# Will this change to a Trainium2 kernel pass its check?

The kernel runs 3 model parts in a row (electra, cnx2, lstm) on the 8 cores of one Trainium2 chip. It is written with Tile and Bass and kept as a source tree under src/, which a build step joins into one file. The check builds it, runs it in the instruction-level simulator with the race detector on, and compares the outputs with a reference. The source before the change passes.

## The change

~~~diff
--- a/src/cnx2/ffn.py
+++ b/src/cnx2/ffn.py
@@ -8,10 +8,10 @@
 def up(env, s, b):
     nc, a, pe, act, dve, pool = env.nc, env.arena, s.pe, s.act, s.dve, s.pool
     s.need(nc.tensor, f"c_wup{b}")
-    for k in range(KT):
+    for k in range(KT if b == 0 else 0):
         heat(env, s.take((k // 2, k % 2)), 1)
     ps = [s.take(bank)[:, PAD:PAD + POS] for bank in UP]
-    heat(env, a.banks[3][:, 0, :], 4)
+    heat(env, a.banks[3][:, 0, :], 0 if b == 0 else 3)
     hall = [a[f"c_hall{h}"][:].rearrange("p r (k t) -> p r k t", k=HK) for h in range(2)]
     def part(m, h):
         for i in range(HK):
--- a/src/common/heat.py
+++ b/src/common/heat.py
@@ -1,5 +1,5 @@
 def heat(env, bank, n):
-    nc, a = env.nc, env.arena
+    nc, a, mm = env.nc, env.arena, None
     for _ in range(n):
         mm = nc.tensor.matmul(bank, lhsT=a["ones"][:], rhs=a["heat"][:], start=True, stop=True)
     return mm
--- a/src/electra/rows.py
+++ b/src/electra/rows.py
@@ -7,7 +7,7 @@
 from src.electra.config import D, EPS, HEADS, KEEP
 Act = mybir.ActivationFunctionType
 HALF = D // 2
-def between(env, s):
+def between(env, s, loads):
     nc, a, vec, x1, pool = env.nc, env.arena, env.arena["e_vec"], env.arena["e_x1"], s.pool
     columns.turn(env, s, "e_stage", 16, (0, 1), "col_a")
     edge_masks(env, s)
@@ -15,6 +15,7 @@
     s.note("e_x1", (pool, pool(nc.gpsimd.tensor_tensor(out=x1[:], in0=a["e_res"][:], in1=vec[:, 0, :], op=Op.add))))
     pool(nc.gpsimd.tensor_tensor(out=a["e_bias"][:], in0=vec[:, 2, :], in1=vec[:, 3, :], op=Op.add))
     s.done(pool, pool.n, "e_res", "e_bias")
+    env.stream.issue_pool(s, loads)
     prepare.cols(env, s, 0, (0, 1))
     prepare.diagonals(env, s, 0, 0, 3)
 def normalize(env, s, parts, residual):
--- a/src/lstm/layer.py
+++ b/src/lstm/layer.py
@@ -1,12 +1,13 @@
+from src.common.heat import heat
 from src.lstm import prepare, rows
-from src.lstm.config import GROUP, STEPS
+from src.lstm.config import GROUP, SLOTS, STEPS
 from src.lstm.post import Post
 from src.lstm.recur import Recurrence
 PLAN = {
-    4: ["0.project"], 5: ["0.share_x", "0.stats"], 6: ["0.turn"], 8: ["1.project"], 9: ["1.share_x", "1.stats"], 10: ["1.turn"], 11: ["0.up"],
+    4: ["0.project"], 5: ["0.share_x", "0.stats"], 6: ["0.turn"], 7: ["0.up"], 8: ["0.down", "1.project"], 9: ["0.share_parts", "1.share_x", "1.stats"],
+    10: ["0.total", "1.turn"], 11: ["0.share_out", "1.up"],
 }
-TAIL = ["2.project", "0.down", "2.share_x", "0.share_parts", "1.up", "2.stats", "2.turn", "1.down", "1.share_parts", "2.up", "0.total", "2.down", "2.share_parts",
-        "0.share_out", "1.total", "1.share_out", "2.total", "2.share_out"]
+TAIL = ["2.project", "2.share_x", "1.down", "1.share_parts", "2.stats", "2.turn", "2.up", "1.total", "2.down", "2.share_parts", "1.share_out", "2.total", "2.share_out"]
 SENDS = ("share_x", "share_parts", "share_out")
 def run(env, s):
     posts, rec = [Post(env, s, g) for g in range(3)], Recurrence(env, s)
@@ -43,8 +44,12 @@
     rec.cell(i)
     if i + 1 < STEPS:
         rec.bias(i + 1)
-        rec.gates_x(i + 1)
+        rec.gates_x(i + 1, range(0, 8))
     rec.share(i)
+    if i + 1 < STEPS:
+        rec.gates_x(i + 1, range(8, SLOTS))
+    if i < 4 or i in (5, 9):
+        heat(env, s.take((3, 0)), 4)
     for name in names:
         if name.split(".")[1] not in SENDS:
             stage(posts, name)
@@ -52,8 +57,8 @@
         rows.turn(env, s, i)
     if i in (1, 2, 7):
         posts[{1: 0, 2: 1, 7: 2}[i]].residual()
-    if i == 3:
+    if i == 1:
         prepare.mlp_bias(env, s)
-    if i in (3, 5, 7):
-        prepare.mlp_gain(env, s, range(2 * (i - 3), 2 * (i - 1)))
+    if i in (2, 3, 4, 5):
+        prepare.mlp_gain(env, s, range(3 * (i - 2), 3 * (i - 1)))
 
--- a/src/lstm/loads.py
+++ b/src/lstm/loads.py
@@ -12,8 +12,8 @@
 def w_in(env):
     src = env.ins["lstm_w_in"].rearrange("(k p) (g u) -> p k g u", p=128, g=4)[:, :, :, bass.ds(env.pid["sp"] * UNITS, UNITS)]
     return [Load("l_win", env.arena["l_win"][:, 6 * h:6 * h + 6, g, :], src[:, 6 * h:6 * h + 6, g, :]) for g in range(4) for h in range(2)]
-def w_back(env):
-    src = env.ins["lstm_w_back"].rearrange("(r s q) (g u) -> s g r q u", r=8, s=SLOTS, q=16, g=4)[:, :, :, :, bass.ds(env.pid["sp"] * UNITS, UNITS)]
+def w_back(env, queue="sp"):
+    src = env.ins["lstm_w_back"].rearrange("(r s q) (g u) -> s g r q u", r=8, s=SLOTS, q=16, g=4)[:, :, :, :, bass.ds(env.pid[queue] * UNITS, UNITS)]
     return [Load("l_wback", env.arena["l_wback"][:, s, g, :], src[s, g]) for s in range(SLOTS) for g in range(4)]
 def mlp_small(env):
     a, ins = env.arena, env.ins
--- a/src/lstm/recur.py
+++ b/src/lstm/recur.py
@@ -13,23 +13,23 @@
         return self.env.arena.banks[0][:, i % 2, 0:G]
     def gates(self, i, lhs, w, slots, start=False, stop=False):
         ps = self.bank(i)
-        for c in range(slots):
+        for c in slots:
             for j in range(CT):
                 mm = self.env.nc.tensor.matmul(ps[BATCH * j:BATCH * j + BATCH, :].rearrange("p (g v) -> p g v", g=4), lhsT=lhs(c),
-                                               rhs=w(c)[:, :, V * j:V * j + V], start=start and c == 0, stop=stop and c == slots - 1)
+                                               rhs=w(c)[:, :, V * j:V * j + V], start=start and c == 0, stop=stop and c == SLOTS - 1)
         return mm
     def bias(self, i):
         a = self.env.arena
         self.s.take((0, i % 2))
-        return self.gates(i, lambda c: a["part"][:], lambda c: a["l_bin"][:], 1, start=True)
-    def gates_x(self, i, stop=False):
+        return self.gates(i, lambda c: a["part"][:], lambda c: a["l_bin"][:], [0], start=True)
+    def gates_x(self, i, slots=range(SLOTS), stop=False):
         a = self.env.arena
-        return self.gates(i, lambda c: a["y1t"][:, c % 6, BATCH * i:BATCH * i + BATCH], lambda c: a["l_win"][:, c, :, :], SLOTS, stop=stop)
+        return self.gates(i, lambda c: a["y1t"][:, c % 6, BATCH * i:BATCH * i + BATCH], lambda c: a["l_win"][:, c, :, :], slots, stop=stop)
     def gates_h(self, i, stop=True):
         a, nc = self.env.arena, self.env.nc
         if i in self.arrived:
             self.mails[(i - 1) % 2].arrived.hold(nc.tensor, self.arrived[i])
-        mm = self.gates(i, lambda c: a["l_hT"][:, i, BATCH * c:BATCH * c + BATCH], lambda c: a["l_wback"][:, weight_slot(c), :, :], SLOTS, stop=stop)
+        mm = self.gates(i, lambda c: a["l_hT"][:, i, BATCH * c:BATCH * c + BATCH], lambda c: a["l_wback"][:, weight_slot(c), :, :], range(SLOTS), stop=stop)
         self.ready = self.s.pe(mm) if stop else None
     def cell(self, i):
         env, s, nc, a = self.env, self.s, self.env.nc, self.env.arena
--- a/src/schedule.py
+++ b/src/schedule.py
@@ -28,8 +28,8 @@
     issue(s, eloads.second(env) + mixed(wide[0:5], thin[0:10]))
     qkv.run(env, s)
     attend.run(env, s)
-    rows.between(env, s)
-    issue(s, eloads.third(env) + cloads.weights(env, 0) + mixed(cloads.weights(env, 1), thin[10:16]) + mixed(wide[5:], thin[16:]) + lloads.initial(env),
+    rows.between(env, s, lloads.w_back(env, "pool")[10:28])
+    issue(s, eloads.third(env) + cloads.weights(env, 0) + mixed(cloads.weights(env, 1), thin[28:34]) + mixed(wide[5:], thin[34:]) + lloads.initial(env),
           gate=s.board["e_mixR"][0])
     marks = rows.mix_out(env, s)
     hid = ffn.up(env, s, marks)
~~~

## Review

How are thin and wide built in src/schedule.py, and where did the w_back loads stand before the change moved the slice 10:28 of them to the pool queue?

~~~text
$ cat -n src/schedule.py | sed -n '1,80p'
1	from src.cnx2 import layer as cnx2
2	from src.cnx2 import loads as cloads
3	from src.cnx2 import prepare as cprep
4	from src.common import columns, constants, exchange
5	from src.common.lines import section
6	from src.common.map import place
7	from src.electra import attend, ffn, leave, qkv, rows
8	from src.electra import loads as eloads
9	from src.lstm import layer as lstm
10	from src.lstm import loads as lloads
11	from src.lstm import prepare
12	from src.lstm import rows as lrows
13	def mixed(wide, thin):
14	    n, out = -(-len(thin) // len(wide)), []
15	    for i, load in enumerate(wide):
16	        out += [load, *thin[n * i:n * i + n]]
17	    return out
18	def electra(env, s):
19	    issue = env.stream.issue
20	    x, small = eloads.first(env)
21	    issue(s, x)
22	    issue(s, small, queue=env.nc.scalar)
23	    constants.build(env, s, 3072)
24	    exchange.hello(env, s)
25	    env.read_core_index()
26	    env.stream.issue_pool(s, eloads.rows(env), columns.loads(env, "e_stage", eloads.vectors(env)), cloads.small(env, 0), cloads.small(env, 1), lloads.state(env))
27	    wide, thin = lloads.w_in(env), lloads.w_back(env)
28	    issue(s, eloads.second(env) + mixed(wide[0:5], thin[0:10]))
29	    qkv.run(env, s)
30	    attend.run(env, s)
31	    rows.between(env, s)
32	    issue(s, eloads.third(env) + cloads.weights(env, 0) + mixed(cloads.weights(env, 1), thin[10:16]) + mixed(wide[5:], thin[16:]) + lloads.initial(env),
33	          gate=s.board["e_mixR"][0])
34	    marks = rows.mix_out(env, s)
35	    hid = ffn.up(env, s, marks)
36	    cprep.cols(env, s, 1, (2, 0))
37	    prepare.initial(env, s, (2, 1))
38	    cprep.diagonals(env, s, 0, 3, 7)
39	    leave.turn(env, s, ffn.down(env, s, hid))
40	    return lloads.mlp_small(env) + lloads.mlp(env)
41	def run(env):
42	    place(env.arena)
43	    constants.identity(env)
44	    with section(env, "main") as s:
45	        left = electra(env, s)
46	        cnx2.run(env, s, left)
47	        posts = lstm.run(env, s)
48	        banks = [b[:] for b in env.arena.banks]
49	        for line in (s.pe, s.act, s.dve):
50	            s.done(line, line.n, *banks)
51	    leave.store(env)
52	    lrows.store(env)
53	    for p in posts:
54	        p.store()
~~~

Where is issue_pool defined and called, and which lines take part in the load stream and the pid table keyed by queue?

~~~text
$ grep -rnE 'issue_pool|env\.pid|\.pid\b|stream' src
src/electra/rows.py:14:    env.stream.hold(nc.gpsimd, "e_res", "e_vec")
src/electra/rows.py:37:    env.stream.hold(nc.tensor, "e_wo")
src/electra/ffn.py:32:    env.stream.hold(nc.tensor, "e_brow", "e_wup")
src/electra/ffn.py:54:    env.stream.hold(nc.tensor, "e_wdown")
src/electra/loads.py:2:from src.common.stream import Load
src/electra/loads.py:19:    a, ins, pid = env.arena, env.ins, env.pid["sp"]
src/electra/qkv.py:9:    pe, act, dve, hold = s.pe, s.act, s.dve, env.stream.hold
src/cnx2/layer.py:11:        env.stream.issue(s, [loads.pop(0) for _ in range(min(n, len(loads)))], gate=(mail.arrived, mail.arrived.n))
src/cnx2/ffn.py:47:    env.stream.hold(nc.tensor, f"c_wdown{b}")
src/cnx2/prepare.py:20:    env.stream.hold(nc.tensor, f"c_wup{b}")
src/cnx2/loads.py:2:from src.common.stream import Load
src/schedule.py:19:    issue = env.stream.issue
src/schedule.py:26:    env.stream.issue_pool(s, eloads.rows(env), columns.loads(env, "e_stage", eloads.vectors(env)), cloads.small(env, 0), cloads.small(env, 1), lloads.state(env))
src/common/stream.py:20:    def issue_pool(self, s, *groups):
src/common/constants.py:28:    m = s.pool(env.nc.gpsimd.tensor_copy(out=env.arena["edge"][:], in_=env.arena["edges"][:, bass.ds(env.pid["pool"], 2)]))
src/common/columns.py:2:from src.common.stream import Load
src/common/columns.py:13:    env.stream.hold(nc.tensor, stage)
src/common/env.py:3:from src.common.stream import Stream
src/common/env.py:11:        self.stream = Stream(self)
src/common/env.py:13:        self.pid = {}
src/common/env.py:15:        self.pid = {"sp": self.nc.sync.partition_id(), "pool": self.nc.gpsimd.partition_id()}
src/lstm/layer.py:28:        env.stream.hold(nc.tensor, "l_bin", "l_win", "l_wback")
src/lstm/prepare.py:6:    env.stream.hold(nc.gpsimd, "l_h0")
src/lstm/prepare.py:18:    env.stream.hold(nc.vector, "l_c0")
src/lstm/prepare.py:26:    env.stream.hold(nc.tensor, "l_wmup")
src/lstm/post.py:28:        src = a["l_y1r"][:, g, bass.ds(self.env.pid["pool"] % 4 * UNITS, UNITS)]
src/lstm/post.py:30:        self.env.stream.hold(self.nc.gpsimd, "l_bo")
src/lstm/post.py:39:        self.env.stream.hold(nc.tensor, "l_wo")
src/lstm/post.py:50:        self.env.stream.hold(nc.gpsimd, "l_bmd")
src/lstm/post.py:115:        self.env.stream.hold(nc.tensor, "l_wmdown")
src/lstm/loads.py:3:from src.common.stream import Load
src/lstm/loads.py:6:    a, ins, u0 = env.arena, env.ins, env.pid["pool"] * UNITS
src/lstm/loads.py:10:    a, b_in = env.arena, env.ins["lstm_b_in"].rearrange("(g u) -> g u", g=4)[:, bass.ds(env.pid["sp"] * UNITS, UNITS)]
src/lstm/loads.py:13:    src = env.ins["lstm_w_in"].rearrange("(k p) (g u) -> p k g u", p=128, g=4)[:, :, :, bass.ds(env.pid["sp"] * UNITS, UNITS)]
src/lstm/loads.py:16:    src = env.ins["lstm_w_back"].rearrange("(r s q) (g u) -> s g r q u", r=8, s=SLOTS, q=16, g=4)[:, :, :, :, bass.ds(env.pid["sp"] * UNITS, UNITS)]
~~~

The search places issue_pool at src/common/stream.py line 20, with holders of l_wback at src/lstm/layer.py line 28; schedule.py shows the new pool loads issued after attend. How does a load issue pick its semaphore, its count and its gate?

~~~text
$ cat -n src/common/stream.py | sed -n '1,70p'
1	RING = 12
2	LOADED = 16
3	class Load:
4	    def __init__(self, name, dst, src):
5	        self.name, self.dst, self.src = name, dst, src
6	class Stream:
7	    def __init__(self, env):
8	        self.env, self.at, self.own, self.here = env, 0, 0, {}
9	        self.ring = [env.tc.alloc_semaphore(f"load{i}") for i in range(RING)]
10	    def issue(self, s, loads, queue=None, gate=None):
11	        eng = queue or self.env.nc.sync
12	        if gate and loads:
13	            gate[0].hold(eng, gate[1])
14	        for load in loads:
15	            slot, turn = self.at % RING, self.at // RING
16	            self.at += 1
17	            if turn:
18	                eng.wait_ge(self.ring[slot], LOADED * turn)
19	            self.start(s, eng, load, self.ring[slot], LOADED * (turn + 1))
20	    def issue_pool(self, s, *groups):
21	        for group in groups:
22	            self.own += 1
23	            sem = self.env.tc.alloc_semaphore(f"pload{self.own}")
24	            for load in group:
25	                self.start(s, self.env.nc.gpsimd, load, sem, LOADED * len(group))
26	    def start(self, s, eng, load, sem, count):
27	        eng.dma_start(out=load.dst, in_=load.src).then_inc(sem, LOADED)
28	        self.here.setdefault(load.name, {})[sem.num] = (sem, count)
29	        s.done_at.setdefault((sem, count), []).append(self.env.arena[load.name][:])
30	    def hold(self, engine, *names, first=None):
31	        for name in names:
32	            for sem, count in [*self.here[name].values()][:first]:
33	                engine.wait_ge(sem, count)
~~~

The search in src/ showed no memory placement for the tiles; schedule.py line 42 calls place from src/common/map.py. Where in the arena does src/common/map.py stack the groups of tiles?

~~~text
$ grep -rnE . src/common/map.py
1:from src.cnx2 import plan as cnx2
2:from src.common import constants
3:from src.electra import plan as electra
4:from src.lstm import plan as lstm
5:def place(a):
6:    small = a.stack(0, constants.PLAN + cnx2.CONSTS + cnx2.SHARED + lstm.CONSTS)
7:    weights = a.stack(small, electra.WEIGHTS)
8:    assert a.stack(small, lstm.MLP + lstm.POST_ROWS) <= weights
9:    kept = a.stack(weights, electra.KEPT + cnx2.MAIL + cnx2.KEPT)
10:    state = a.stack(kept, lstm.STATE)
11:    bridge = a.stack(state, electra.CONSTS + electra.BRIDGE)
12:    work = max(a.stack(bridge, electra.FRONT), a.stack(bridge, electra.BACK), a.stack(state, cnx2.WORK))
13:    cweights = a.stack(work, cnx2.WEIGHTS)
14:    assert a.stack(work, lstm.POST) <= cweights
15:    end = a.stack(cweights, lstm.RECUR)
16:    print("arena:", a.base, small, weights, kept, state, bridge, work, cweights, end)
~~~

The change alters PLAN, TAIL and the per-step order in src/lstm/layer.py. How do run and step in that file place stages, turns and preparations?

~~~text
$ cat -n src/lstm/layer.py | sed -n '1,60p'
1	from src.lstm import prepare, rows
2	from src.lstm.config import GROUP, STEPS
3	from src.lstm.post import Post
4	from src.lstm.recur import Recurrence
5	PLAN = {
6	    4: ["0.project"], 5: ["0.share_x", "0.stats"], 6: ["0.turn"], 8: ["1.project"], 9: ["1.share_x", "1.stats"], 10: ["1.turn"], 11: ["0.up"],
7	}
8	TAIL = ["2.project", "0.down", "2.share_x", "0.share_parts", "1.up", "2.stats", "2.turn", "1.down", "1.share_parts", "2.up", "0.total", "2.down", "2.share_parts",
9	        "0.share_out", "1.total", "1.share_out", "2.total", "2.share_out"]
10	SENDS = ("share_x", "share_parts", "share_out")
11	def run(env, s):
12	    posts, rec = [Post(env, s, g) for g in range(3)], Recurrence(env, s)
13	    rows.gather(env, s)
14	    for i in range(STEPS):
15	        step(env, s, rec, posts, i)
16	    rec.close()
17	    rec.mails[(STEPS - 1) % 2].arrived.hold(env.nc.vector, rec.arrived[STEPS])
18	    posts[2].keep(STEPS - 1)
19	    for name in TAIL:
20	        stage(posts, name)
21	    return posts
22	def stage(posts, name):
23	    g, what = name.split(".")
24	    getattr(posts[int(g)], what)()
25	def step(env, s, rec, posts, i):
26	    nc, names = env.nc, PLAN.get(i, [])
27	    if i == 0:
28	        env.stream.hold(nc.tensor, "l_bin", "l_win", "l_wback")
29	        s.need(nc.tensor, "part", "l_start")
30	        rec.bias(0)
31	        rec.gates_h(0, stop=False)
32	        s.need(nc.tensor, "y1t_first")
33	        rec.ready = s.pe(rec.gates_x(0, stop=True))
34	        s.need(nc.tensor, "y1t")
35	    else:
36	        rec.gates_h(i)
37	        for e in (nc.vector, nc.gpsimd):
38	            rec.mails[(i - 1) % 2].arrived.hold(e, rec.arrived[i])
39	        posts[(i - 1) // GROUP].keep(i - 1)
40	    for name in names:
41	        if name.split(".")[1] in SENDS:
42	            stage(posts, name)
43	    rec.cell(i)
44	    if i + 1 < STEPS:
45	        rec.bias(i + 1)
46	        rec.gates_x(i + 1)
47	    rec.share(i)
48	    for name in names:
49	        if name.split(".")[1] not in SENDS:
50	            stage(posts, name)
51	    if i in (0, 1, 2):
52	        rows.turn(env, s, i)
53	    if i in (1, 2, 7):
54	        posts[{1: 0, 2: 1, 7: 2}[i]].residual()
55	    if i == 3:
56	        prepare.mlp_bias(env, s)
57	    if i in (3, 5, 7):
58	        prepare.mlp_gain(env, s, range(2 * (i - 3), 2 * (i - 1)))
~~~

Pool loads wait on no gate (stream.py lines 20 to 25); before the change all l_wback loads from index 10 on stood behind the e_mixR gate, the first ten in an issue without a gate; map.py stacks RECUR after cweights. Which tiles and sizes are in the lstm plan, l_wback among them?

~~~text
$ grep -rnE . src/lstm/plan.py
1:from src.common.arena import BF16, F32
2:from src.lstm.config import BATCH, CT, H, MID, ROWS, SLOTS, STEPS, UNITS, V
3:RECUR = [("l_win", (128, SLOTS, 4, UNITS), BF16), ("l_wback", (128, SLOTS, 4, UNITS), BF16)]
4:MLP = [("l_wmup", (128, SLOTS, MID), BF16), ("l_wmdown", (128, 3, H), BF16), ("l_wo", (128, SLOTS, UNITS), BF16)]
5:CONSTS = [
6:    ("l_bin", (128, 4, UNITS), BF16), ("l_bo", (128, UNITS), BF16), ("l_bmd", (128, UNITS), BF16), ("l_stage", (27, 128), BF16),
7:    ("l_col", (128, 27), F32), ("l_colb", (128, 27), BF16), ("l_bmup", (128, 3), F32),
8:]
9:STATE = [
10:    ("l_h0", (BATCH, H), BF16), ("l_h0p", (BATCH, H), BF16), ("l_c0", (128, V), BF16), ("l_hT", (128, STEPS + 1, SLOTS * BATCH), BF16),
11:    ("l_if", (128, 2, 2 * V), F32), ("l_o", (128, 2, V), F32), ("l_gc", (128, 2 * V), F32), ("l_m", (128, 2 * V), F32), ("l_tc", (128, V), F32),
12:    ("l_h", (128, V), BF16), ("l_hs", (V, 2, 128), BF16),
13:]
14:POST_ROWS = [
15:    ("l_y1r", (128, 3, 768), BF16), ("l_tr", (128, SLOTS, ROWS), BF16), ("l_xall", (128, 2, 8, UNITS), BF16), ("l_nT", (128, 2, SLOTS, ROWS), BF16),
16:]
17:POST = [
18:    ("l_xres", (128, 2, UNITS), F32), ("l_xo", (128, 3, UNITS), F32), ("l_xs", (128, UNITS), BF16),
19:    ("l_stats", (128, 24), F32), ("l_mv", (128, 2, 8), F32), ("l_nx", (128, H), BF16),
20:    ("l_hid", (128, 3, ROWS), BF16), ("l_psend", (128, H), BF16), ("l_precv", (128, 3, 8, UNITS), BF16),
21:    ("l_own", (128, UNITS), BF16), ("l_out", (128, 3, 8, UNITS), BF16),
22:]
~~~

The order of PLAN and TAIL now runs down and project of two groups close together. Which banks, tiles and waits do the stages in src/lstm/post.py use, from the first line to stats?

~~~text
$ cat -n src/lstm/post.py | sed -n '1,75p'
1	from concourse import bass, mybir
2	from concourse.alu_op_type import AluOpType as Op
3	from src.common import norm
4	from src.common.arena import BF16
5	from src.common.exchange import Mail
6	from src.lstm.config import BATCH, EPS, H, ROWS, SLOTS, UNITS, weight_slot
7	Act = mybir.ActivationFunctionType
8	class Post:
9	    def __init__(self, env, s, g):
10	        self.env, self.s, self.g, self.a, self.nc = env, s, g, env.arena, env.nc
11	        self.x_mail, self.p_mail, self.o_mail = (Mail(env, f"l_{n}{g}") for n in ("x", "p", "o"))
12	    def note(self, key, line, m):
13	        self.s.note(f"{key}{self.g}", (line, m))
14	    def need(self, engine, *keys):
15	        self.s.need(engine, *(f"{key}{self.g}" for key in keys))
16	    def sent_before(self, key, engine):
17	        if self.g:
18	            self.s.need(engine, f"{key}{self.g - 1}")
19	    def keep(self, step):
20	        a, i = self.a, step % 4
21	        if i == 0 and self.g:
22	            self.s.need(self.nc.vector, f"l_tr_read{self.g - 1}")
23	        src = a["l_hT"][:, step + 1, :].rearrange("p (c b) -> p c b", b=BATCH)
24	        self.note("kept", self.s.dve, self.s.dve(self.nc.vector.tensor_copy(out=a["l_tr"][:, :, BATCH * i:BATCH * i + BATCH], in_=src)))
25	        self.s.done(self.s.dve, self.s.dve.n, "l_tr", "l_hT")
26	    def residual(self):
27	        a, g = self.a, self.g
28	        src = a["l_y1r"][:, g, bass.ds(self.env.pid["pool"] % 4 * UNITS, UNITS)]
29	        self.s.need(self.nc.gpsimd, f"l_y1r{g}")
30	        self.env.stream.hold(self.nc.gpsimd, "l_bo")
31	        if g == 2:
32	            self.s.need(self.nc.gpsimd, "x_sent0")
33	        self.note("xres", self.s.pool, self.s.pool(self.nc.gpsimd.tensor_tensor(out=a["l_xres"][:, g % 2, :], in0=src, in1=a["l_bo"][:], op=Op.add)))
34	        self.s.done(self.s.pool, self.s.pool.n, "l_y1r", "l_bo", "l_xres")
35	    def project(self):
36	        a, nc, s, g = self.a, self.nc, self.s, self.g
37	        ps, xo = s.take((2, 0))[:, 0:UNITS], a["l_xo"][:, g, :]
38	        self.need(nc.tensor, "kept")
39	        self.env.stream.hold(nc.tensor, "l_wo")
40	        for c in range(SLOTS):
41	            mm = nc.tensor.matmul(ps, lhsT=a["l_tr"][:, c, :], rhs=a["l_wo"][:, weight_slot(c), :], start=c == 0, stop=c == SLOTS - 1)
42	        m = s.pe(mm)
43	        s.pe.hold(nc.vector, m)
44	        self.note("l_tr_read", s.pe, m)
45	        self.need(nc.vector, "xres")
46	        x = s.dve(nc.vector.tensor_tensor(out=xo, in0=ps, in1=a["l_xres"][:, g % 2, :], op=Op.add))
47	        s.give((2, 0), s.dve, x)
48	        s.dve.hold(nc.gpsimd, x)
49	        self.sent_before("x_sent", nc.gpsimd)
50	        self.env.stream.hold(nc.gpsimd, "l_bmd")
51	        c = s.pool(nc.gpsimd.tensor_copy(out=a["l_xs"][:], in_=xo))
52	        self.note("xs", s.pool, c)
53	        s.pool.hold(nc.gpsimd, c)
54	        self.note("xo", s.pool, s.pool(nc.gpsimd.tensor_tensor(out=xo, in0=xo, in1=a["l_bmd"][:], op=Op.add)))
55	        s.done(s.pe, m, "l_tr", "l_wo")
56	        s.done(s.dve, x, "l_xres", "l_xo")
57	        s.done(s.pool, s.pool.n, "l_xo", "l_xs", "l_bmd")
58	    def share_x(self):
59	        self.need(self.nc.gpsimd, "xs")
60	        m = self.x_mail.send(self.env, self.a["l_xall"][:, self.g % 2, :, :], self.a["l_xs"][:], "repeat", "R p f -> S p R f")
61	        self.note("xall", self.x_mail.arrived, m)
62	        self.s.done(self.x_mail.arrived, m, "l_xall")
63	        self.note("x_sent", self.x_mail.sent, self.x_mail.sent.n)
64	        self.s.done(self.x_mail.sent, self.x_mail.sent.n, "l_xs")
65	    def stats(self):
66	        a, nc, s = self.a, self.nc, self.s
67	        x, mv = a["l_xall"][:, self.g % 2, :, :].rearrange("p r f -> p (r f)"), a["l_mv"][:, self.g % 2, :]
68	        self.need(nc.vector, "xall")
69	        for i in range(3):
70	            norm.row_chunk_stats(self.env, s, a["l_stats"][:], i, x[:, 512 * i:512 * i + 512])
71	        m = norm.row_scale(self.env, s, a["l_stats"][:], 3, mv, EPS, root="pool")
72	        self.note("scale", s.pool, m)
73	        s.done(s.dve, s.dve.n, "l_xall", "l_stats", "l_mv")
74	        s.done(s.pool, m, "l_mv", "half")
75	    def turn(self):
~~~

Which banks, tiles and waits do the stages that follow stats use, in lines 76 to 155 of post.py?

~~~text
$ cat -n src/lstm/post.py | sed -n '76,155p'
76	        a, nc, s = self.a, self.nc, self.s
77	        x, mv = a["l_xall"][:, self.g % 2, :, :].rearrange("p r f -> p (r f)"), a["l_mv"][:, self.g % 2, :]
78	        self.need(nc.vector, "scale")
79	        for h in range(2):
80	            m = norm.row_normal(self.env, s, a["l_nx"][:, 768 * h:768 * h + 768], x[:, 768 * h:768 * h + 768], mv)
81	            s.dve.hold(nc.tensor, m)
82	            ps = s.take((2, h)).bitcast(BF16)
83	            for c in range(6):
84	                mm = nc.tensor.transpose(ps[:, 128 * c:128 * c + 128], a["l_nx"][:, 768 * h + 128 * c:768 * h + 128 * c + 128], a["ident"][:])
85	            m = s.pe(mm)
86	            out, src = a["l_nT"][:, self.g % 2, 6 * h:6 * h + 6, :], ps[:, 0:768].rearrange("p (c r) -> p c r", c=6)
87	            if h == 0:
88	                s.pe.hold(nc.scalar, m)
89	                self.note("nT0_", s.act, s.act(nc.scalar.activation(out, src, Act.Copy)))
90	                s.give((2, 0), s.act, s.act.n)
91	            else:
92	                s.pe.hold(nc.vector, m)
93	                self.note("nT1_", s.dve, s.dve(nc.vector.tensor_copy(out=out, in_=src)))
94	                s.give((2, 1), s.dve, s.dve.n)
95	        s.done(s.pe, s.pe.n, "l_nx", "ident")
96	        s.done(s.act, s.act.n, "l_nT")
97	        s.done(s.dve, s.dve.n, "l_nT", "l_nx", "l_mv", "l_xall")
98	    def up(self, ms=range(3)):
99	        a, nc, s = self.a, self.nc, self.s
100	        self.need(nc.tensor, "nT0_", "nT1_")
101	        s.need(nc.tensor, "l_wmup")
102	        s.need(nc.scalar, "l_bmup")
103	        for m in ms:
104	            ps = s.take((3, 0))[:, ROWS * m:ROWS * m + ROWS]
105	            for k in range(SLOTS):
106	                mm = nc.tensor.matmul(ps, lhsT=a["l_wmup"][:, k, 128 * m:128 * m + 128], rhs=a["l_nT"][:, self.g % 2, k, :], start=k == 0, stop=k == SLOTS - 1)
107	            s.pe.hold(nc.scalar, s.pe(mm))
108	            self.note("hid", s.act, s.act(nc.scalar.activation(a["l_hid"][:, m, :], ps, Act.Relu, bias=a["l_bmup"][:, m:m + 1])))
109	            s.give((3, 0), s.act, s.act.n)
110	        s.done(s.pe, s.pe.n, "l_nT", "l_wmup")
111	        s.done(s.act, s.act.n, "l_hid", "l_bmup")
112	    def down(self, ns=range(3)):
113	        a, nc, s = self.a, self.nc, self.s
114	        self.need(nc.tensor, "hid")
115	        self.env.stream.hold(nc.tensor, "l_wmdown")
116	        for e in (nc.scalar, nc.vector):
117	            self.sent_before("p_sent", e)
118	        for n in ns:
119	            bank = ((3, 1), (2, 0), (2, 1))[n]
120	            ps = s.take(bank)
121	            for m in range(3):
122	                mm = nc.tensor.matmul(ps, lhsT=a["l_hid"][:, m, :], rhs=a["l_wmdown"][:, m, 512 * n:512 * n + 512], start=m == 0, stop=m == 2)
123	            m = s.pe(mm)
124	            out = a["l_psend"][:, 512 * n:512 * n + 512]
125	            if n == 1:
126	                s.pe.hold(nc.scalar, m)
127	                self.note(f"part{n}_", s.act, s.act(nc.scalar.activation(out, ps, Act.Copy)))
128	                s.give(bank, s.act, s.act.n)
129	            else:
130	                s.pe.hold(nc.vector, m)
131	                self.note(f"part{n}_", s.dve, s.dve(nc.vector.tensor_copy(out=out, in_=ps)))
132	                s.give(bank, s.dve, s.dve.n)
133	        s.done(s.pe, s.pe.n, "l_hid", "l_wmdown")
134	        s.done(s.act, s.act.n, "l_psend")
135	        s.done(s.dve, s.dve.n, "l_psend")
136	    def share_parts(self):
137	        for n in range(3):
138	            self.need(self.nc.gpsimd, f"part{n}_")
139	        m = self.p_mail.send(self.env, self.a["l_precv"][:, self.g, :, :], self.a["l_psend"][:], "rearrange", "R p (S f) -> S p R f")
140	        self.note("precv", self.p_mail.arrived, m)
141	        self.s.done(self.p_mail.arrived, m, "l_precv")
142	        self.note("p_sent", self.p_mail.sent, self.p_mail.sent.n)
143	        self.s.done(self.p_mail.sent, self.p_mail.sent.n, "l_psend")
144	    def total(self):
145	        a, nc, s, g = self.a, self.nc, self.s, self.g
146	        ps = s.take((3, 0))[:, 0:UNITS]
147	        self.need(nc.tensor, "precv")
148	        for r in range(8):
149	            mm = nc.tensor.matmul(ps, lhsT=a["ident"][:], rhs=a["l_precv"][:, g, r, :], start=r == 0, stop=r == 7)
150	        m = s.pe(mm)
151	        s.pe.hold(nc.vector, m)
152	        self.need(nc.vector, "xo")
153	        self.sent_before("o_sent", nc.vector)
154	        self.note("own", s.dve, s.dve(nc.vector.tensor_tensor(out=a["l_own"][:], in0=ps, in1=a["l_xo"][:, g, :], op=Op.add)))
155	        s.give((3, 0), s.dve, s.dve.n)
~~~

The points to check so far: heat on bank 3 half 0, mlp bias against gain order, early down and total stages, ungated pool loads. What do take, give, need, hold and done guarantee?

~~~text
$ cat -n src/common/lines.py | sed -n '1,80p'
1	from contextlib import contextmanager
2	class Line:
3	    def __init__(self, tc, name, step=1, fresh=False):
4	        self.sem, self.step, self.n, self.name = tc.alloc_semaphore(name, fresh=fresh), step, 0, name
5	    def __call__(self, inst):
6	        inst.then_inc(self.sem, self.step)
7	        self.n += self.step
8	        return self.n
9	    def hold(self, engine, mark):
10	        engine.wait_ge(self.sem, mark)
11	class Section:
12	    def __init__(self, env, done):
13	        self.env, self.done_at, self.board, self.credit = env, done, {}, {}
14	        self.pe, self.act, self.dve, self.pool = env.lines
15	    def done(self, line, mark, *names):
16	        whole = [self.env.arena[n][:] if isinstance(n, str) else self.env.arena.pair_of(n) for n in names]
17	        self.done_at.setdefault((line.sem, mark), []).extend(whole)
18	    def close_lines(self):
19	        for line in (*self.env.lines, *self.env.transfers):
20	            if line.n:
21	                self.done_at.setdefault((line.sem, line.n), [])
22	    def note(self, name, *marks):
23	        self.board[name] = marks
24	    def need(self, engine, *names):
25	        for name in names:
26	            for line, mark in self.board[name]:
27	                line.hold(engine, mark)
28	    def meet(self, *engines):
29	        for engine in engines:
30	            for line in self.env.lines:
31	                line.hold(engine, line.n)
32	    def give(self, bank, line, mark):
33	        self.credit[bank] = (line, mark)
34	    def take(self, bank):
35	        if bank in self.credit:
36	            line, mark = self.credit.pop(bank)
37	            line.hold(self.env.nc.tensor, mark)
38	        return self.env.arena.banks[bank[0]][:, bank[1], :]
39	@contextmanager
40	def section(env, name):
41	    done = {}
42	    with env.tc.tile_critical(name=name, done=done):
43	        sec = Section(env, done)
44	        yield sec
45	        sec.close_lines()
~~~

The change drops the takes of the first loop for block 1 in src/cnx2/ffn.py, while block 1 still heats bank 3 half 0. Which banks does UP hold, what is KT used for, and who reads those banks in this file?

~~~text
$ cat -n src/cnx2/ffn.py | sed -n '1,75p'
1	from concourse import mybir
2	from concourse.alu_op_type import AluOpType as Op
3	from src.cnx2.config import COL, HK, KT, MT, OWN, PAD, POS, WIN
4	from src.common.heat import heat
5	from src.common.views import windows
6	Act = mybir.ActivationFunctionType
7	UP = ((3, 0), (3, 1), (0, 0))
8	def up(env, s, b):
9	    nc, a, pe, act, dve, pool = env.nc, env.arena, s.pe, s.act, s.dve, s.pool
10	    s.need(nc.tensor, f"c_wup{b}")
11	    for k in range(KT):
12	        heat(env, s.take((k // 2, k % 2)), 1)
13	    ps = [s.take(bank)[:, PAD:PAD + POS] for bank in UP]
14	    heat(env, a.banks[3][:, 0, :], 4)
15	    hall = [a[f"c_hall{h}"][:].rearrange("p r (k t) -> p r k t", k=HK) for h in range(2)]
16	    def part(m, h):
17	        for i in range(HK):
18	            k = HK * h + i
19	            mm = nc.tensor.matmul(ps[m].rearrange("p (r t) -> p r t", t=OWN), lhsT=a[f"c_wup{b}"][:, k, 128 * m:128 * m + 128],
20	                                  rhs=hall[h][:, :, i, :], start=k == 0, stop=k == KT - 1)
21	        return mm
22	    s.need(nc.tensor, "c_hall0")
23	    part(0, 0)
24	    part(1, 0)
25	    s.need(nc.tensor, "c_hall1")
26	    marks = [pe(part(0, 1)), pe(part(1, 1))]
27	    part(2, 0)
28	    marks.append(pe(part(2, 1)))
29	    for m in range(MT):
30	        pe.hold(nc.scalar, marks[m])
31	        g = act(nc.scalar.activation(a["c_hid"][:, m, :], ps[m], Act.Gelu_apprx_tanh, bias=a[f"c_bup{b}"][:, m:m + 1]))
32	        s.give(UP[m], act, g)
33	        act.hold(nc.vector, g)
34	        q = dve(nc.vector.scalar_tensor_tensor(out=a["c_junk"][:, m, :], in0=a["c_hid"][:, m, :], scalar=1.0, in1=a["c_hid"][:, m, :], op0=Op.mult, op1=Op.mult, accum_out=a["c_ssq"][:, m:m + 1]))
35	        dve.hold(nc.gpsimd, q)
36	        z = pool(nc.gpsimd.tensor_tensor(out=a["c_size"][:, m:m + 1], in0=a["c_ssq"][:, m:m + 1], in1=a["half"][:, 2:3], op=Op.pow))
37	    s.note("c_size", (pool, z))
38	    s.note("c_hid", (act, g))
39	    s.done(pe, pe.n, "c_hall0", "c_hall1", f"c_wup{b}")
40	    s.done(act, g, f"c_bup{b}")
41	    s.done(dve, dve.n, "c_junk", "c_ssq")
42	    s.done(pool, z, "c_ssq")
43	def down(env, s, b, mail):
44	    nc, a, pe, act, dve = env.nc, env.arena, s.pe, s.act, s.dve
45	    ps = [s.take((k // 2, k % 2)) for k in range(KT)]
46	    w, evac, ls = a[f"c_wdown{b}"], [], a[f"c_col{b}"][:, COL["ls"]:COL["ls"] + KT]
47	    env.stream.hold(nc.tensor, f"c_wdown{b}")
48	    s.need(nc.tensor, "c_hid_0")
49	    for k in range(KT):
50	        nc.tensor.matmul(ps[k][:, PAD:PAD + POS], lhsT=w[:, 0, 128 * k:128 * k + 128], rhs=a["c_hid"][:, 0, :], start=True, stop=False)
51	    s.need(nc.tensor, "c_hid_1", "c_hid_2")
52	    for e in (nc.scalar, nc.vector):
53	        mail[0].sent.hold(e, mail[0].sent.n)
54	        mail[1].sent.hold(e, mail[1].sent.n)
55	    for k in range(KT):
56	        for m in (1, 2):
57	            mm = nc.tensor.matmul(ps[k][:, PAD:PAD + POS], lhsT=w[:, m, 128 * k:128 * k + 128], rhs=a["c_hid"][:, m, :], start=False, stop=m == 2)
58	        mark = pe(mm)
59	        src = windows(ps[k], 0, OWN, 8, WIN)
60	        dst = a["c_send"][:, k // HK, :, :].rearrange("p s (k t) -> p s k t", k=HK)[:, :, k % HK, :]
61	        if k % 2 == 0:
62	            pe.hold(nc.scalar, mark)
63	            evac.append((act, act(nc.scalar.activation(dst, src, Act.Copy, scale=ls[:, k:k + 1]))))
64	        else:
65	            pe.hold(nc.vector, mark)
66	            evac.append((dve, dve(nc.vector.tensor_scalar_mul(dst, src, ls[:, k:k + 1]))))
67	        s.give((k // 2, k % 2), *evac[k])
68	        if k % HK == HK - 1:
69	            h = k // HK
70	            for line, m in evac[-2:]:
71	                line.hold(nc.gpsimd, m)
72	            arrived = mail[h].send(env, a["c_recv"][:, h, :, :], a["c_send"][:, h, :, :].rearrange("p s f -> p (s f)"), "rearrange", "R p (S f) -> S p R f")
73	            s.note(f"c_recv{h}", (mail[h].arrived, arrived))
74	    s.done(pe, pe.n, f"c_wdown{b}", "c_hid")
75	    s.done(act, act.n, "c_send", f"c_col{b}")
~~~

The mlp bias moves from step 3 to step 1 and the gains to steps 2 to 5. What does src/lstm/prepare.py wait for, which banks does it take, and how are bias and gain on l_wmup ordered?

~~~text
$ cat -n src/lstm/prepare.py | sed -n '1,60p'
1	from src.common import columns, fold
2	from src.common.arena import BF16
3	from src.lstm.config import BATCH, SLOTS, V, weight_slot
4	def initial(env, s, bank):
5	    nc, a = env.nc, env.arena
6	    env.stream.hold(nc.gpsimd, "l_h0")
7	    h0 = a["l_h0p"][:].rearrange("b (s c) -> b s c", s=SLOTS)
8	    m = s.pool(nc.gpsimd.tensor_copy(out=h0.rearrange("b s (r q) -> b s r q", r=8), in_=a["l_h0"][:].rearrange("b (r s q) -> b s r q", r=8, q=16)))
9	    s.done(s.pool, m, "l_h0", "l_h0p")
10	    ps = s.take(bank).bitcast(BF16)
11	    s.pool.hold(nc.tensor, m)
12	    for c in range(SLOTS):
13	        mm = nc.tensor.transpose(ps[:, BATCH * c:BATCH * c + BATCH], h0[:, weight_slot(c), :], a["ident"][0:BATCH, 0:BATCH])
14	    m = s.pe(mm)
15	    s.pe.hold(nc.vector, m)
16	    m2 = s.dve(nc.vector.tensor_copy(out=a["l_hT"][:, 0, :], in_=ps[:, 0:SLOTS * BATCH]))
17	    s.give(bank, s.dve, m2)
18	    env.stream.hold(nc.vector, "l_c0")
19	    last = s.dve(nc.vector.tensor_copy(out=a["l_gc"][:, V:2 * V], in_=a["l_c0"][:]))
20	    s.note("l_start", (s.dve, last))
21	    s.done(s.pe, m, "l_h0p")
22	    s.done(s.dve, last, "l_c0")
23	def mlp_bias(env, s):
24	    nc, a, col = env.nc, env.arena, env.arena["l_col"]
25	    columns.turn(env, s, "l_stage", 27, (3, 1), "l_col", "l_colb")
26	    env.stream.hold(nc.tensor, "l_wmup")
27	    s.need(nc.tensor, "l_colb")
28	    m = fold.bias(env, s, a["l_wmup"], SLOTS, 3, a["l_colb"][:, 12:24], col[:, 24:27], a["l_bmup"][:], (3, 1))
29	    s.note("l_bmup", (s.dve, m))
30	    s.done(s.pe, s.pe.n, "l_colb")
31	    s.dve.hold(nc.gpsimd, m)
32	def mlp_gain(env, s, ks):
33	    m = fold.gain(env, s, env.arena["l_wmup"], env.arena["l_col"], ks, s.pool)
34	    s.note("l_wmup", (s.pool, m))
35	    s.done(s.pool, m, "l_wmup", "l_col")
~~~

lstm/prepare.py uses fold.bias and fold.gain for l_wmup; line 31 makes the pool engine wait for the bias mark. Which engine scales l_wmup in src/common/fold.py, and what does it wait for?

~~~text
$ cat -n src/common/fold.py | sed -n '1,60p'
1	from concourse.alu_op_type import AluOpType as Op
2	def bias(env, s, w, kt, mt, col, b_up, out, bank):
3	    nc, ps = env.nc, s.take(bank)
4	    for m in range(mt):
5	        for k in range(kt):
6	            mm = nc.tensor.matmul(ps[:, m:m + 1], lhsT=w[:, k, 128 * m:128 * m + 128], rhs=col[:, k:k + 1], start=k == 0, stop=k == kt - 1)
7	    m = s.pe(mm)
8	    s.pe.hold(nc.vector, m)
9	    m = s.dve(nc.vector.tensor_tensor(out=out, in0=ps[:, 0:mt], in1=b_up, op=Op.add))
10	    s.give(bank, s.dve, m)
11	    return m
12	def gain(env, s, w, col, ks, line):
13	    eng = env.nc.gpsimd if line is s.pool else env.nc.vector
14	    for k in ks:
15	        m = line(eng.tensor_scalar(out=w[:, k, :], in0=w[:, k, :], scalar1=col[:, k:k + 1], scalar2=None, op0=Op.mult))
16	    return m
~~~

The pool hold in lstm/prepare.py line 31 orders the bias before later gains; fold.py itself sets no order between them. Limits on Pool registers or ring space for the new loads stay open. Does the changed kernel pass?

## Verdict

1. Changed: 18 l_wback loads move ungated to Pool, block 1 skips the loop of takes and heats and keeps 3 heats on (3, 0), block 0 drops its 4 there, lstm stages move earlier, gates_x is split, heat is added.
2. Loads: map.py lines 13 to 15 stack RECUR above the cnx2 weights and assert POST ends below it, so the early writes hit no other tile. One group gives 18 times 16 = 288, which stream.py line 33 waits for in full.
3. Banks: a credit stays until the next take (lines.py 32 to 38). UP still takes (3, 0) before the heat, and down takes six banks. Each lstm heat takes (3, 0) first; the one at step 9 comes after Post.up's give at step 7.
4. Gates: the open sums use bank pair 0; the stop flag now tests SLOTS - 1; gates_x still closes the sum at step 0 and gates_h the later ones.
5. MLP: bias at step 1 precedes gain at step 2 through prepare.py line 31; gains cover 12 slots by step 5, before 0.up at step 7.
6. Post, the heaviest risk: l_precv arrives at step 9 over cnx2 weights. The Pool hold on arrivals (layer.py 37 to 38) puts each send after the peers' preceding step, hence after their cnx2 matmuls. l_hid is ordered by PE; l_psend by sent_before, whose note still comes first. 0.total at step 10 waits for step 9 sends, which wait for nothing later: no cycle.
7. Open: Pool ring or register limits for 18 dynamic loads, weighed as unlikely.

Forecast: passes.

## The check

~~~text
tile_stack_electra_cnx2_lstm.py: 40 modules, 1522 lines
Relative error of output 0 in the simulator: 4.167e-03
Relative error of output 1 in the simulator: 5.174e-03
Relative error of output 2 in the simulator: 6.087e-03
1 passed
~~~

## What the pass rests on

The run passed with the three relative errors printed, which answers that the changed kernel passes. The tested wait is the one on the group of 18 gpsimd transfers into l_wback, because they left the gated sync stream. Does the first use of l_wback fail when the tensor engine waits for the ring semaphores but not for that group?

The change moves 18 of the 48 loads of l_wback to the gpsimd queue under one new semaphore, whose full count is 18 times 16 = 288 (src/common/stream.py lines 20 to 25). The hold at step 0 in src/lstm/layer.py is the point where the tensor engine waits for that count before gates_h reads l_wback. The patch keeps the waits for the ring semaphores and takes away the wait for 288. The loads likely land long before in time, so the values can be right, but nothing then orders the transfers with the matmuls, which the race detector should report.

~~~diff
--- a/src/lstm/layer.py
+++ b/src/lstm/layer.py
@@ -26,7 +26,10 @@
 def step(env, s, rec, posts, i):
     nc, names = env.nc, PLAN.get(i, [])
     if i == 0:
-        env.stream.hold(nc.tensor, "l_bin", "l_win", "l_wback")
+        env.stream.hold(nc.tensor, "l_bin", "l_win")
+        for sem, count in env.stream.here["l_wback"].values():
+            if count != 16 * 18:
+                nc.tensor.wait_ge(sem, count)
         s.need(nc.tensor, "part", "l_start")
         rec.bias(0)
         rec.gates_h(0, stop=False)
~~~

Data race: the race detector should raise RaceCondition on l_wback, between a gpsimd load of the moved group and the tensor engine's matmul in gates_h at step 0. The build itself should succeed.

~~~text
tile_stack_electra_cnx2_lstm.py: 40 modules, 1525 lines
E   concourse.bass_interp.WorkerRaceCondition: Worker process crashed during simulation: 1 (exit code 1), 2 (exit code 1), 3 (exit code 1), 4 (exit code 1), 5 (exit code 1), 6 (exit code 1), 7 (exit code 1), 8 (exit code 1)
E   Worker 1 raised bass_rust.RaceCondition: Single-core race (core 0)
E   READ(timed_kernel/l_wback_222) without proper synchronization with prior op WRITE(timed_kernel/l_wback_222) that updates pload6 to 48, but this READ only waited on pload6 >= 0. The prior op is SDMA packets on SWDGE queue 0 (qPoolDynamic) engines 0,1,2,3,4,5,6,7 (#32 on engine 0).
E   Prior Instruction I-634 :  PL DMACopy out=[dt.bfloat16@timed_kernel/l_wback_222_set+2304:[[9216, 128], [1, 1], [1, 192]], R64[Pool_bcreg0_lo:Pool_bcreg0_hi]] in=[dt.bfloat16@lstm_w_back_set:R[Pool_tmp_4364][[1179648, 8], [6144, 16], [1, 192]], R64[Pool_bcreg0_lo:Pool_bcreg0_hi]] queue=qPoolDynamic mode=Copy oob_is_err=True cce_op=AluOpType.bypass single_packet=False ant_dge_precooked=False  update:S[pload6]+=16 layer=timed_kernel
E   Current Instruction I-1708 :  PE Matmult out=[dt.float32@pair0_set:[[1024, 32], [1, 192]]] in=[dt.bfloat16@timed_kernel/l_wback_222_set+2304:[[9216, 128], [192, 4], [1, 48]], dt.bfloat16@timed_kernel/l_hT_149_set+32:[[4992, 128], [1, 32]]] start_tensor_calc=False stop_tensor_calc=False tile_size=(128, 32) tile_position=(0, 0)  layer=timed_kernel
E   Prior WRITE AP: PhysicalAccessPattern(ap=[[9216, 128], [1, 1], [1, 192]], offset=2304, dtype=dt.bfloat16, dynamic_ap_info=None, memref='timed_kernel/l_wback_222', memsetref='timed_kernel/l_wback_222_set', shape_register=None, bass_ap=None)
E   Current READ AP: PhysicalAccessPattern(ap=[[9216, 128], [192, 4], [1, 48]], offset=2304, dtype=dt.bfloat16, dynamic_ap_info=None, memref='timed_kernel/l_wback_222', memsetref='timed_kernel/l_wback_222_set', shape_register=None, bass_ap=None)
E   Shadow view of prior WRITE:291
E   Shadow view of current READ:1135
E   Prior Instruction Traceback:
E     File "test_sim_stack_electra_cnx2_lstm.py", line 1161, in test_tile_stack_electra_cnx2_lstm
E       _rtest()
E     File "test_sim_stack_electra_cnx2_lstm.py", line 867, in test_tile_stack_electra_cnx2_lstm
E       _ret = tile_stack_electra_cnx2_lstm_kernel(tc, ins, outs)
E     File "src/main.py:13, in tile_stack_electra_cnx2_lstm_kernel
E       schedule__run(common_env__Env(tc, ins, outs))
E     File "src/schedule.py:45, in schedule__run
E       left = schedule__electra(env, s)
E     File "src/schedule.py:31, in schedule__electra
E       electra_rows__between(env, s, lstm_loads__w_back(env, "pool")[10:28])
E     File "src/electra/rows.py:18, in electra_rows__between
E       env.stream.issue_pool(s, loads)
E     File "src/common/stream.py:25, in issue_pool
E       self.start(s, self.env.nc.gpsimd, load, sem, common_stream__LOADED * len(group))
E     File "src/common/stream.py:27, in start
E       eng.dma_start(out=load.dst, in_=load.src).then_inc(sem, common_stream__LOADED)
E   Current Instruction Traceback:
E     File "test_sim_stack_electra_cnx2_lstm.py", line 1161, in test_tile_stack_electra_cnx2_lstm
E       _rtest()
E     File "test_sim_stack_electra_cnx2_lstm.py", line 867, in test_tile_stack_electra_cnx2_lstm
E       _ret = tile_stack_electra_cnx2_lstm_kernel(tc, ins, outs)
E     File "src/main.py:13, in tile_stack_electra_cnx2_lstm_kernel
E       schedule__run(common_env__Env(tc, ins, outs))
E     File "src/schedule.py:47, in schedule__run
E       posts = lstm_layer__run(env, s)
E     File "src/lstm/layer.py:16, in lstm_layer__run
E       lstm_layer__step(env, s, rec, posts, i)
E     File "src/lstm/layer.py:35, in lstm_layer__step
E       rec.gates_h(0, stop=False)
E     File "src/lstm/recur.py:32, in gates_h
...
E     File "src/lstm/recur.py:18, in gates
E       mm = self.env.nc.tensor.matmul(ps[lstm_config__BATCH * j:lstm_config__BATCH * j + lstm_config__BATCH, :].rearrange("p (g v) -> p g v", g=4), lhsT=lhs(c),
E   caused by RuntimeError: in instruction I-1708: OpDebugInfo(OpDebugInfoData { op_name: None, tensorizer_id: None, filename: Some("tile_stack_electra_cnx2_lstm.py"), lineno: Some(1237), bass_funcname: Some("lstm_recur__Recurrence.gates"), kernel_name: Some("test_tile_stack_electra_cnx2_lstm:timed_kernel"), 
E   (The other workers' errors are in this exception's `raised`, and on stderr.)
1 failed
~~~

## Why

The change issues 18 of the l_wback loads on the gpsimd queue under one new semaphore, pload6. Stream.start in src/common/stream.py records it with the group's full count, 288, and the hold at step 0 in src/lstm/layer.py makes the tensor engine wait for it before gates_h. With only that wait removed, the check reported a RaceCondition: a matmul read l_wback having waited on pload6 >= 0, after a gpsimd load that raises pload6 to 48. The runs do not isolate the earlier Post stages, the dropped takes, the added heats or the split of gates_x. To carry away: before and after the change, the hold waited for each semaphore recorded for l_wback, and leaving out pload6 in the changed kernel gave a race.

Read before the verdict: src/schedule.py:1-80, src/common/stream.py:1-70, src/lstm/layer.py:1-60, src/lstm/post.py:1-75, src/lstm/post.py:76-155, src/common/lines.py:1-80, src/cnx2/ffn.py:1-75, src/lstm/prepare.py:1-60, src/common/fold.py:1-60.
